# Will this change to a Trainium2 kernel pass its check?

The kernel runs 3 model parts in a row (internlm, longf, tinymoe) on the 8 cores of one Trainium2 chip. It is written with Tile and Bass and kept as a source tree under src/, which a build step joins into one file. The check builds it, runs it in the instruction-level simulator with the race detector on, and compares the outputs with a reference. The source before the change passes.

## The change

~~~diff
--- a/src/common/exchange.py
+++ b/src/common/exchange.py
@@ -13,6 +13,18 @@
         sem = self.handle.sems[self.used]
         self.used += 1
         return sem, first.send(self.tc, self.handle, sem, pairs), wholes
+    def probe(self, landing, src):
+        sems = self.handle.sems[self.used : self.used + 7]
+        self.used += 7
+        gain = {}
+        for rank, arm in first.arms(self.tc, first.ENGINE.Pool):
+            if rank == 0:
+                self.handle.wait_entry_barrier(synchronizes=[landing])
+                continue
+            to, mask = first.route(arm)
+            self.handle.remote_dma(landing[:, 16 * rank - 16 : 16 * rank], src, remote_sem=sems[rank - 1], pid=to.pnc, routing_id=to.rid, dma_engine_mask=mask)
+            gain.setdefault(rank, mask.bit_count())
+        return [(sem, gain[n + 1], [landing[:, 16 * n : 16 * n + 16]]) for n, sem in enumerate(sems)]
     def collect(self, received, store, *queues):
         first.collect(self.tc, self.handle, received, store, *queues)
     def gather(self, out, src, pattern, **sizes):
--- a/src/internlm/output.py
+++ b/src/internlm/output.py
@@ -21,6 +21,8 @@
     for columns, engine in zip(NEAR, ("act", "dve")):
         share(k, k.parts, plan, i, columns, part[:, columns], engine)
     rows.scatter(link, plan.near_parts[i][:], part[:])
+    if i == 1:
+        plan.probed = link.probe(plan.probe_at[:], part[:, 0:16])
 def near_sum(k, link, plan, i):
     for columns, engine in zip(NEAR, ("act", "dve")):
         sums(k, k.flips, plan, [i], columns, [plan.near_parts[i][:, columns]], plan.y_rows[i][:, columns], engine)
--- a/src/internlm/plan.py
+++ b/src/internlm/plan.py
@@ -22,6 +22,7 @@
         self.y_rows = {i: s.take("y_rows", [ROWS, READ], BF16, "attn1-ffn2") for i in tiles if i}
         self.x_rows = s.take("x_rows", [OWN, WIDTH], BF16, "load-crit2")
         self.first_xT = a.sbuf("first_xT", [P, STEPS, P], BF16, s.at, "attn1-attn2")
+        self.probe_at = a.sbuf("probe_at", [P, 112], BF16, D + 7680, "load-crit2")
         self.y_far = s.take("y_far", [OWN, FAR], BF16, "crit2-moe")
         self.y_first = s.take("y_first", [ROWS, READ], BF16, "crit2-moe")
         self.far = k.nc.dram_tensor("far", [CORES, OWN, FAR], BF16)
--- a/src/schedule.py
+++ b/src/schedule.py
@@ -44,8 +44,8 @@
         self.load(loads1.first_loads(self.k, self.one))
         self.core, self.pool_core = self.k.nc.sync.partition_id(), self.k.nc.gpsimd.partition_id()
         one, two = self.one, self.two
-        arrivals = (*one.near_parts.values(), *one.y_near.values(), *one.far_parts, two.near_mix_all, two.near_parts, two.near_out_rows)
-        self.connect([t[:] for t in arrivals], len(arrivals), spare=LATER_SENDS)
+        arrivals = (*one.near_parts.values(), *one.y_near.values(), *one.far_parts, two.near_mix_all, two.near_parts, two.near_out_rows, one.probe_at)
+        self.connect([t[:] for t in arrivals], len(arrivals) + 6, spare=LATER_SENDS)
     def internlm(self):
         k, p = self.k, self.one
         def kv(i, c):
@@ -86,6 +86,7 @@
     def longf(self):
         k, p = self.k, self.two
         def last_links():
+            self.link.collect(self.one.probed, lambda: None)
             arrivals = (p.mix_all, p.midT_all, *p.parts, self.three.parts, self.three.y_all)
             self.connect([*(t[:] for t in arrivals), self.one.far[:, :, :], self.one.first[:, :, :]], 8, "last")
         group = attention2.near_group()
~~~

## Review

The diff adds a method probe in src/common/exchange.py that takes seven semaphores from self.handle.sems and sends with remote_dma under first.route. This look starts from that hunk: what do the neighbouring methods in the file do with sems, used and collect?

~~~text
$ cat -n src/common/exchange.py | sed -n '1,60p'
1	from contextlib import contextmanager
2	from src.common import first
3	from src.common.types import CHIP
4	class Exchange:
5	    def __init__(self, tc, handle, spare):
6	        self.tc, self.handle, self.used = tc, handle, spare
7	    def _send(self, out, src, **pattern):
8	        sem = self.handle.sems[self.used]
9	        self.used += 1
10	        got = self.handle.remote_dma_broadcast_einops(out, src, remote_sem=sem, **pattern)
11	        self.handle.wait_inc(sem, got, acquire=[out])
12	    def to_first(self, wholes, pairs):
13	        sem = self.handle.sems[self.used]
14	        self.used += 1
15	        return sem, first.send(self.tc, self.handle, sem, pairs), wholes
16	    def collect(self, received, store, *queues):
17	        first.collect(self.tc, self.handle, received, store, *queues)
18	    def gather(self, out, src, pattern, **sizes):
19	        self._send(out, src, repeat=pattern, sizes=sizes)
20	    def scatter(self, out, src, pattern, **sizes):
21	        self._send(out, src, rearrange=pattern, sizes=sizes)
22	@contextmanager
23	def exchange(tc, outs, sends, stream=None, spare=0):
24	    with tc.collective(replica_groups=CHIP, shared_outs=outs, sems=sends + spare, stream=stream) as handle:
25	        yield Exchange(tc, handle, spare)
~~~

The lines showed that Exchange starts used at spare, that _send calls wait_inc right after its send, and that collect hands over to first.collect. From the import of src.common.first: what do arms, route, send and collect do, and which engines send and wait there?

~~~text
$ cat -n src/common/first.py | sed -n '1,70p'
1	from concourse.replica_groups import PhysicalAddress, get_dma_mask_from_physical, logical_to_physical_core_id
2	from src.common.types import CORES, ENGINE
3	NODE = 128
4	def arms(tc, *engines):
5	    for arm in tc.SwitchCoreId(list(engines), n=NODE):
6	        yield arm.logical % CORES, arm
7	def route(arm):
8	    phys = int(logical_to_physical_core_id(arm.logical - arm.logical % CORES, arm.node_id_4))
9	    return PhysicalAddress.from_phys(phys, node_id=arm.node_id_4), get_dma_mask_from_physical(arm.pa.phys, phys)
10	def send(tc, handle, sem, pairs):
11	    gains = 0
12	    for rank, arm in arms(tc, ENGINE.Pool):
13	        if rank == 0:
14	            handle.wait_entry_barrier(synchronizes=[landing(0) for landing, _ in pairs])
15	            continue
16	        first, mask = route(arm)
17	        for landing, src in pairs:
18	            handle.remote_dma(landing(rank), src, remote_sem=sem, pid=first.pnc, routing_id=first.rid, dma_engine_mask=mask)
19	        gains += mask.bit_count() * len(pairs) if arm.logical < CORES else 0
20	    return gains
21	def on_first(tc, store):
22	    for rank, _ in arms(tc, ENGINE.SP):
23	        if rank == 0:
24	            store()
25	def collect(tc, handle, received, store, *queues):
26	    for rank, _ in arms(tc, ENGINE.Pool, *queues):
27	        if rank == 0:
28	            for sem, gain, landings in received:
29	                handle.wait_inc(sem, gain, acquire=landings)
30	            store()
~~~

The lines showed send, and collect when no queues are passed, working in Pool arms over 128 logical cores, rank 0 calling wait_entry_barrier and wait_inc, ranks 1 to 7 calling remote_dma. Hazards now named: the seven semaphores against the pool, the gain of each, the landing's bytes, the late wait. From the diff's src/schedule.py hunks: what are LATER_SENDS and connect?

~~~text
$ cat -n src/schedule.py | sed -n '1,80p'
1	from contextlib import ExitStack
2	from src import score
3	from src.common.exchange import exchange
4	from src.common.pe import keep_warm
5	from src.common.program import Program
6	from src.common.types import ENGINE, F32, P
7	from src.internlm import attention as attention1
8	from src.internlm import loads as loads1
9	from src.internlm import output as output1
10	from src.internlm import qkv as qkv1
11	from src.internlm import tokens as tokens1
12	from src.internlm.plan import Plan as Plan1
13	from src.longf import attention as attention2
14	from src.longf import loads as loads2
15	from src.longf import near, own
16	from src.longf import params as params2
17	from src.longf import qkv as qkv2
18	from src.longf import tokens as tokens2
19	from src.longf.plan import Plan as Plan2
20	from src.tinymoe import experts as experts3
21	from src.tinymoe import loads as loads3
22	from src.tinymoe import output as output3
23	from src.tinymoe import tokens as tokens3
24	from src.tinymoe.pipeline import Pipeline
25	from src.tinymoe.plan import Plan as Plan3
26	LATER_SENDS = 8
27	class Schedule:
28	    def __init__(self, k):
29	        self.k = k
30	        self.one, self.two, self.three = Plan1(k), Plan2(k), Plan3(k)
31	        self.links = ExitStack()
32	        self.link = self.mark = None
33	        self.steps = self.internlm() | self.longf() | self.tinymoe()
34	    def connect(self, outs, sends, stream=None, spare=0):
35	        self.links.close()
36	        self.link = self.links.enter_context(exchange(self.k.tc, outs, sends, stream, spare))
37	    def play(self, steps):
38	        for step in steps:
39	            self.mark = step.after
40	            self.steps[step.name](*step.numbers)
41	    def load(self, loads):
42	        self.k.stream.load(loads, self.mark)
43	    def begin(self):
44	        self.load(loads1.first_loads(self.k, self.one))
45	        self.core, self.pool_core = self.k.nc.sync.partition_id(), self.k.nc.gpsimd.partition_id()
46	        one, two = self.one, self.two
47	        arrivals = (*one.near_parts.values(), *one.y_near.values(), *one.far_parts, two.near_mix_all, two.near_parts, two.near_out_rows)
48	        self.connect([t[:] for t in arrivals], len(arrivals), spare=LATER_SENDS)
49	    def internlm(self):
50	        k, p = self.k, self.one
51	        def kv(i, c):
52	            if c == 0:
53	                qkv1.open_bank(k, p, i)
54	            qkv1.project(k, p, i, c, (1, 2), c == 0, (i, c) == (0, 1))
55	        def q(i, c):
56	            if (i, c) == (0, 0):
57	                qkv1.open_bank(k, p, i)
58	            qkv1.project(k, p, i, c, (0,), (i, c) == (0, 0), c == 1)
59	        return {
60	            "load_w_o": lambda: self.load(loads1.output_loads(k, p, self.core)),
61	            "stats": lambda i: tokens1.statistics(k, p, i),
62	            "flip": lambda i: tokens1.flip_tokens(k, p, i),
63	            "spread_gain": lambda: tokens1.spread_gain(k, p),
64	            "scale": lambda i: tokens1.scale_tokens(k, p, i),
65	            "kv": kv,
66	            "q": q,
67	            "turn": lambda i: qkv1.turn_heads(k, p, i),
68	            "turn_key": lambda: qkv1.turn_heads(k, p, 0, qkv1.KEY),
69	            "turn_query": lambda: qkv1.turn_heads(k, p, 0, qkv1.QUERY),
70	            "flip_key": lambda: qkv1.flip_heads(k, p, 0, qkv1.KEY),
71	            "flip_query": lambda: qkv1.flip_heads(k, p, 0, qkv1.QUERY),
72	            "flip_heads": lambda i: qkv1.flip_heads(k, p, i),
73	            "weigh": lambda i: attention1.weigh(k, p, i),
74	            "begin_weights": lambda i: attention1.begin_weights(k, p, i),
75	            "end_weights": lambda i: attention1.end_weights(k, p, i),
76	            "flip_weights": lambda i: attention1.flip_weights(k, p, i),
77	            "mix": lambda i: attention1.mix_values(k, p, i),
78	            "near_part": lambda i: output1.near_part(k, self.link, p, i),
79	            "near_sum": lambda i: output1.near_sum(k, self.link, p, i),
80	            "far_part": lambda i: output1.far_part(k, self.link, p, i),
~~~

The same hunks of src/schedule.py reach into longf, where last_links gains the collect of one.probed before the second connect. This look continues the file: what else sends or waits on the first link?

~~~text
$ cat -n src/schedule.py | sed -n '81,150p'
81	            "far_sum": lambda: output1.far_sum(k, p),
82	            "send_far": lambda: output1.send_far(self.link, p),
83	            "store_near": lambda *tiles: output1.store_near(k, p, tiles),
84	            "store_far": lambda: output1.store_far(k, self.link, p),
85	        }
86	    def longf(self):
87	        k, p = self.k, self.two
88	        def last_links():
89	            arrivals = (p.mix_all, p.midT_all, *p.parts, self.three.parts, self.three.y_all)
90	            self.connect([*(t[:] for t in arrivals), self.one.far[:, :, :], self.one.first[:, :, :]], 8, "last")
91	        group = attention2.near_group()
92	        tile = attention2.tile_group
93	        near_steps = (
94	            lambda: near.begin_projection(k, p, self.one),
95	            lambda: near.end_projection(k, p),
96	            lambda: near.norm_mid(k, p),
97	            lambda: near.flip_mid(k, p),
98	            lambda: near.lift(k, p),
99	            lambda: near.begin_lower(k, p),
100	            lambda: near.lower(k, self.link, p),
101	            lambda: near.sum_parts(k, self.link, p),
102	        )
103	        near_attention = (
104	            lambda: attention2.score_heads(k, p, group),
105	            lambda: attention2.soften(k, p, group),
106	            lambda: attention2.flip_weights(k, p, group),
107	            lambda: (attention2.mix_values(k, p, group, p.near_mix[:]), attention2.gather_near(self.link, p)),
108	        )
109	        own_steps = (
110	            lambda: attention2.scatter_own(self.link, p),
111	            lambda: own.project(k, p),
112	            lambda: own.gather_mid(k, self.link, p),
113	            lambda: own.scatter_parts(self.link, p, 0),
114	            lambda: own.scatter_parts(self.link, p, 1),
115	            lambda: own.add(k, p),
116	            lambda: own.finish(k, p),
117	            lambda: own.send(self.link, p),
118	        )
119	        return {
120	            "mark": lambda n: k.marks.pass_by(k.nc.tensor, n),
121	            "mark_sent": lambda n: k.marks.pass_by(k.nc.gpsimd, n),
122	            "hold_sends": lambda n: k.marks.hold_sends(n),
123	            "late_consts": lambda: k.consts.late(),
124	            "wake": lambda n: keep_warm(k.nc, k.flips.take("warm", [P, P], F32)[:], k.consts.ident[:], n),
125	            "warm": lambda n, bank=0: keep_warm(k.nc, k.arena.psum("warm", [P, 512], F32, bank)[:], p.w_o[:, 0, 0:512], 2 * n),
126	            "near_consts": lambda: near.constants(k, p),
127	            "flip_rows": lambda: params2.flip_rows(k, p),
128	            "spread_norm": lambda n: own.spread_norm(k, p, n),
129	            "flip2": lambda j: tokens2.flip_tokens(k, p, self.one, j),
130	            "project2": lambda j: qkv2.project(k, p, j),
131	            "flip_heads2": lambda j: qkv2.flip_heads(k, p, j),
132	            "links": last_links,
133	            "load_heads": lambda: self.load(loads2.head_loads(k, p, self.pool_core)),
134	            "load_biases": lambda: self.load(loads2.bias_loads(k, p, self.core)),
135	            "load_rows": lambda: self.load(loads2.row_loads(k, p)),
136	            "load_own": lambda: loads2.load_own_rows(k, p, self.one),
137	            "weigh2": lambda j: attention2.weigh(k, p, tile(j)),
138	            "flip_weights2": lambda j: attention2.flip_weights(k, p, tile(j)),
139	            "mix2": lambda j: attention2.mix_values(k, p, tile(j), attention2.owned(p, j)),
140	            "near_attend": lambda n: near_attention[n](),
141	            "near": lambda n: near_steps[n](),
142	            "own": lambda n: own_steps[n](),
143	            "own_lift": lambda f: own.lift(k, p, f),
144	            "own_lower": lambda s: own.lower(k, p, s),
145	        }
146	    def tinymoe(self):
147	        k, p = self.k, self.three
148	        sums, hidden = {}, {}
149	        def lift(x, *quarters):
150	            for quarter in quarters or range(4):
~~~

By the diff the new sem count is len(arrivals) + 6 plus 8 spare, and last_links collects one.probed before connect closes the old exchange. From the plan.py hunk: where does probe_at at D + 7680 lie, and who else is placed on its 224 bytes per partition between load and crit2?

~~~text
$ cat -n src/internlm/plan.py | sed -n '1,60p'
1	from src.common.arena import A, B, C, D, Ring
2	from src.common.memory import GATHERED, WORK, WORK_END, X_OWN, Y_ALL
3	from src.common.types import BF16, CORES, F32, P
4	from src.internlm.config import ANGLE_PARTS, CHUNKS, FAR, HEAD, OWN, QUERIES, READ, ROWS, STEPS, TILES, TURNED, WEIGHTS, WIDTH
5	class Plan:
6	    def __init__(self, k):
7	        a = k.arena
8	        tiles = range(TILES)
9	        self.x = [a.sbuf("x", [P, WIDTH], BF16, C + 4096 * i, "load-attn1") for i in tiles]
10	        s, self.w = k.area(C + 20_480, C + 36_864), [[None] * len(WEIGHTS) for _ in range(CHUNKS)]
11	        for w in (1, 2, 0):
12	            for c in range(CHUNKS):
13	                name, width = WEIGHTS[w]
14	                self.w[c][w] = s.take(name, [P, STEPS // CHUNKS, width], BF16, "load-attn1" if w else "load-attn2")
15	        self.xT = Ring(a, "xT", [P, STEPS, P], BF16, A, 2, "attn1")
16	        s = k.area(GATHERED, D + 36_864)
17	        self.near_parts = {i: s.take("near_parts", [P, READ], BF16, "load-attn2") for i in tiles if i}
18	        self.far_parts = [s.take("far_parts", [P, FAR if i else WIDTH], BF16, "load-crit2") for i in tiles]
19	        self.w_o = s.take("w_o", [P, QUERIES, WIDTH], BF16, "load-crit2")
20	        s = k.area(Y_ALL, Y_ALL + 20_480)
21	        self.y_near = {i: s.take("y_near", [P, READ], BF16, "load-attn2") for i in tiles if i}
22	        self.y_rows = {i: s.take("y_rows", [ROWS, READ], BF16, "attn1-ffn2") for i in tiles if i}
23	        self.x_rows = s.take("x_rows", [OWN, WIDTH], BF16, "load-crit2")
24	        self.first_xT = a.sbuf("first_xT", [P, STEPS, P], BF16, s.at, "attn1-attn2")
25	        self.y_far = s.take("y_far", [OWN, FAR], BF16, "crit2-moe")
26	        self.y_first = s.take("y_first", [ROWS, READ], BF16, "crit2-moe")
27	        self.far = k.nc.dram_tensor("far", [CORES, OWN, FAR], BF16)
28	        self.first = k.nc.dram_tensor("first", [CORES, ROWS, READ], BF16)
29	        self.near_part = Ring(a, "near_part", [P, READ], BF16, B + 33_792, 2, "attn1-attn2")
30	        self.far_part = Ring(a, "far_part", [P, WIDTH], BF16, B + 25_600, 2, "proj1-attn2")
31	        self.junk = Ring(a, "junk", [P, WIDTH], BF16, A + 24_576, 1, "load-attn1")
32	        self.xg = Ring(a, "xg", [P, WIDTH], BF16, A + 28_672, 2, "load-attn1")
33	        self.gain = a.sbuf("gain", [P, WIDTH], BF16, B + 25_600, "load-attn1")
34	        self.gain_row = a.sbuf("gain_row", [1, WIDTH], BF16, B + 29_696, "load")
35	        s = k.area(WORK, WORK_END)
36	        self.angles = [
37	            [s.take(name, [P, len(part), HEAD // 2], BF16, "load-attn1") for name in ("cos", "sin")] for part in ANGLE_PARTS
38	        ]
39	        self.root = s.take("root", [P, TILES], F32, "load-attn1")
40	        self.mean_square = s.take("mean_square", [P, TILES], F32, "load-attn1")
41	        self.raw = s.ring("raw", [P, TURNED, HEAD], BF16, 1, "attn1")
42	        self.qk = s.ring("qk", [P, TURNED, HEAD], BF16, 1, "attn1")
43	        self.part = s.ring("part", [P, 2, TURNED, HEAD], BF16, 1, "attn1")
44	        self.qkT = s.take("qkT", [P, TILES, TURNED, P], BF16, "attn1")
45	        self.v = s.take("v", [P, TILES, HEAD], BF16, "attn1")
46	        self.weights = s.ring("weights", [P, TILES, P], BF16, 2, "attn1")
47	        self.weightsT = s.ring("weightsT", [P, TILES, QUERIES, P], BF16, 1, "attn1")
48	        self.small = s.ring("small", [P, 4, QUERIES], F32, 4, "attn1")
49	        self.mix = k.area(X_OWN, Y_ALL).ring("mix", [P, QUERIES, P], BF16, TILES, "attn1-attn2")
50	        self.scaled, self.flipped, self.projected, self.heads, self.scored, self.weighted, self.mixed = {}, {}, {}, {}, {}, {}, {}
51	    def angles_of(self, i):
52	        part = next(n for n, tiles in enumerate(ANGLE_PARTS) if i in tiles)
53	        return [t[:, i - ANGLE_PARTS[part][0], :] for t in self.angles[part]]
~~~

That plan hunk places probe_at by an address built on the name D with the life load-crit2. This look follows a.sbuf and D over the tree: which lines place tensors by D, and which regions bound them?

~~~text
$ grep -rnE '\bD\b|\.sbuf\(|def (sbuf|take|psum)|crit2|Regions?\(|class .*(Stack|Arena|Shelf)' src
src/tinymoe/plan.py:1:from src.common.arena import A, B, C, D
src/tinymoe/plan.py:8:    (B, "load-moe", B + 2 * MATRIX, "crit2-moe"),
src/tinymoe/plan.py:18:            self.gate.append(a.sbuf("gate", [P, STEPS, HIDDEN], BF16, lift, lift_life))
src/tinymoe/plan.py:19:            self.up.append(a.sbuf("up", [P, STEPS, HIDDEN], BF16, lift + MATRIX, lift_life))
src/tinymoe/plan.py:20:            self.down.append(a.sbuf("down", [P, HIDDEN_STEPS, WIDTH], BF16, lower, lower_life))
src/tinymoe/plan.py:28:        d = k.area(D + 3520, GATHERED)
src/tinymoe/plan.py:35:        self.hidden = k.area(D, D + 1536).ring("hidden3", [P, HIDDEN_STEPS, TOKENS], BF16, 2, "moe-moe2")
src/tinymoe/plan.py:43:        self.part = a.sbuf("part3", [TOKENS, WIDTH], BF16, C, "moe2-out")
src/internlm/plan.py:1:from src.common.arena import A, B, C, D, Ring
src/internlm/plan.py:9:        self.x = [a.sbuf("x", [P, WIDTH], BF16, C + 4096 * i, "load-attn1") for i in tiles]
src/internlm/plan.py:16:        s = k.area(GATHERED, D + 36_864)
src/internlm/plan.py:18:        self.far_parts = [s.take("far_parts", [P, FAR if i else WIDTH], BF16, "load-crit2") for i in tiles]
src/internlm/plan.py:19:        self.w_o = s.take("w_o", [P, QUERIES, WIDTH], BF16, "load-crit2")
src/internlm/plan.py:23:        self.x_rows = s.take("x_rows", [OWN, WIDTH], BF16, "load-crit2")
src/internlm/plan.py:24:        self.first_xT = a.sbuf("first_xT", [P, STEPS, P], BF16, s.at, "attn1-attn2")
src/internlm/plan.py:25:        self.y_far = s.take("y_far", [OWN, FAR], BF16, "crit2-moe")
src/internlm/plan.py:26:        self.y_first = s.take("y_first", [ROWS, READ], BF16, "crit2-moe")
src/internlm/plan.py:33:        self.gain = a.sbuf("gain", [P, WIDTH], BF16, B + 25_600, "load-attn1")
src/internlm/plan.py:34:        self.gain_row = a.sbuf("gain_row", [1, WIDTH], BF16, B + 29_696, "load")
src/common/arena.py:4:A, B, C, D = (n * SLOT for n in range(4))
src/common/arena.py:8:PHASES = ("load", "attn1", "proj1", "attn2", "crit2", "ffn2", "moe", "moe2", "out")
src/common/arena.py:11:class Arena:
src/common/arena.py:30:    def sbuf(self, name, shape, dtype, at, life):
src/common/arena.py:33:    def psum(self, name, shape, dtype, bank):
src/common/arena.py:45:    def take(self, name, shape, dtype, life):
src/common/arena.py:46:        return self.arena.sbuf(name, shape, dtype, self._room(name, shape, dtype), life)
src/common/arena.py:52:    def take(self, name, shape, dtype):
src/common/arena.py:61:    def take(self):
src/common/memory.py:1:from src.common.arena import C, D, END
src/common/memory.py:11:GATHERED = D + 8192
src/longf/plan.py:1:from src.common.arena import D
src/longf/plan.py:21:        self.weights = s.ring("weights2", [P, 3, P], BF16, 4, "attn2-crit2")
src/longf/plan.py:22:        self.weightsT = s.ring("weights2T", [P, 3, P], BF16, 4, "attn2-crit2")
src/longf/plan.py:23:        self.small = s.ring("small2", [P, 4, HEADS], F32, 4, "attn2-crit2")
src/longf/plan.py:24:        self.qkv = s.take("qkv2", [P, TILES, QKV], BF16, "attn2-crit2")
src/longf/plan.py:25:        self.qkT = s.take("qk2T", [P, 2, TOKENS], BF16, "attn2-crit2")
src/longf/plan.py:29:        self.near_wide = s.take("near_wide", [NEAR, WIDTH], BF16, "crit2")
src/longf/plan.py:34:        self.xT = s.ring("x2T", [P, STEPS, P], BF16, 2, "attn2-crit2")
src/longf/plan.py:35:        self.near_mix = s.take("near_mix", [P, NEAR], BF16, "attn2-crit2")
src/longf/plan.py:36:        self.near_mask = s.take("near_mask", [NEAR, NEAR_TILES * P], BF16, "attn2-crit2")
(53 lines in all)
~~~

The diff puts probe_at from D + 7680 to D + 7680 + 224 bytes, below GATHERED at D + 8192; the lines showed D areas of src/tinymoe/plan.py beginning at D and D + 3520, and the list was cut at 40 of 53 lines. Which lines of src/common/memory.py bound the other regions around D, and which areas start at them?

~~~text
$ grep -rnE '= [CDA-Z_0-9 +(]*[0-9_]+$|k\.area\(|^[A-Z_]+, .*=|SLOT|\(D,|D \+ |D -|def (area|_room)|LiveRange|hold_sends' src
src/tinymoe/config.py:1:TOKENS = 96
src/tinymoe/config.py:2:WIDTH = 1536
src/tinymoe/config.py:3:SOURCE_WIDTH = 768
src/tinymoe/config.py:4:EXPERTS = 5
src/tinymoe/config.py:5:HIDDEN = 512
src/tinymoe/config.py:9:BANK_COLUMNS = 512
src/tinymoe/plan.py:5:MATRIX = 12_288
src/tinymoe/plan.py:21:        s = k.area(WORK + 2048, WORK_END - 1760)
src/tinymoe/plan.py:28:        d = k.area(D + 3520, GATHERED)
src/tinymoe/plan.py:35:        self.hidden = k.area(D, D + 1536).ring("hidden3", [P, HIDDEN_STEPS, TOKENS], BF16, 2, "moe-moe2")
src/tinymoe/plan.py:39:        s = k.area(GATHERED, GATHERED + 10_240)
src/tinymoe/loads.py:3:PIECES = 2
src/score.py:51:hold_sends = step("hold_sends")
src/schedule.py:26:LATER_SENDS = 8
src/schedule.py:122:            "hold_sends": lambda n: k.marks.hold_sends(n),
src/internlm/config.py:2:TOKENS = 640
src/internlm/config.py:3:WIDTH = 2048
src/internlm/config.py:7:HEAD = 128
src/internlm/config.py:8:QUERIES = 2
src/internlm/config.py:10:TURNED = QUERIES + 1
src/internlm/config.py:13:CHUNKS = 2
src/internlm/config.py:15:READ = 768
src/internlm/config.py:18:BANK = 512
src/internlm/plan.py:10:        s, self.w = k.area(C + 20_480, C + 36_864), [[None] * len(WEIGHTS) for _ in range(CHUNKS)]
src/internlm/plan.py:16:        s = k.area(GATHERED, D + 36_864)
src/internlm/plan.py:20:        s = k.area(Y_ALL, Y_ALL + 20_480)
src/internlm/plan.py:35:        s = k.area(WORK, WORK_END)
src/internlm/plan.py:49:        self.mix = k.area(X_OWN, Y_ALL).ring("mix", [P, QUERIES, P], BF16, TILES, "attn1-attn2")
src/internlm/attention.py:6:BANK_TILES = 4
src/internlm/qkv.py:5:QUERY, KEY = range(QUERIES), range(QUERIES, TURNED)
src/common/first.py:3:NODE = 128
src/common/first.py:11:    gains = 0
src/common/arena.py:3:SLOT = 36_864
src/common/arena.py:4:A, B, C, D = (n * SLOT for n in range(4))
src/common/arena.py:5:SMALL = 4 * SLOT
src/common/arena.py:6:END = 212_800
src/common/arena.py:7:BANK = 2048
src/common/arena.py:16:        self.count = 0
src/common/arena.py:18:        self.count += 1
src/common/arena.py:40:    def _room(self, name, shape, dtype, count=1):
(83 lines in all)
~~~

The list was cut at 40 of 83 lines and showed no line of src/common/memory.py beyond the D + 8192 known before, so the bounds stay open; src/tinymoe/plan.py:28 opens D + 3520 to GATHERED. Which memory.py lines and which area, take and ring lines of the plans cover D + 7680 to D + 7904?

~~~text
$ grep -rnE '(^(GATHERED|WORK|WORK_END|X_OWN|Y_ALL|[A-Z]+(_[A-Z]+)*) = .*\b(C|D|END|GATHERED|X_OWN|Y_ALL|WORK|WORK_END|SMALL)\b)|\bd\.(take|ring)|area\((D|GATHERED|C|X_|Y_|P|L|N|S|O)|import .*\b(GATHERED|WORK)\b|\b(small|late|consts?|x_own|mid)[a-z_]* = .*(a\.sbuf|area)' src
src/tinymoe/plan.py:2:from src.common.memory import GATHERED, WORK, WORK_END
src/tinymoe/plan.py:28:        d = k.area(D + 3520, GATHERED)
src/tinymoe/plan.py:29:        self.scale = d.take("scale3", [TOKENS, 1], F32, "moe")
src/tinymoe/plan.py:30:        self.high = d.take("high", [TOKENS, 1], BF16, "moe")
src/tinymoe/plan.py:31:        self.low = d.take("low", [TOKENS, 1], F32, "moe")
src/tinymoe/plan.py:32:        self.scales = d.take("scales", [TOKENS, 2, TOKENS], BF16, "moe")
src/tinymoe/plan.py:33:        self.yT = d.take("yT", [P, source, TOKENS], BF16, "moe-moe2")
src/tinymoe/plan.py:34:        self.squares = d.take("squares", [P, source, TOKENS], BF16, "moe")
src/tinymoe/plan.py:35:        self.hidden = k.area(D, D + 1536).ring("hidden3", [P, HIDDEN_STEPS, TOKENS], BF16, 2, "moe-moe2")
src/tinymoe/plan.py:39:        s = k.area(GATHERED, GATHERED + 10_240)
src/internlm/plan.py:2:from src.common.memory import GATHERED, WORK, WORK_END, X_OWN, Y_ALL
src/internlm/plan.py:10:        s, self.w = k.area(C + 20_480, C + 36_864), [[None] * len(WEIGHTS) for _ in range(CHUNKS)]
src/internlm/plan.py:16:        s = k.area(GATHERED, D + 36_864)
src/internlm/plan.py:20:        s = k.area(Y_ALL, Y_ALL + 20_480)
src/internlm/plan.py:49:        self.mix = k.area(X_OWN, Y_ALL).ring("mix", [P, QUERIES, P], BF16, TILES, "attn1-attn2")
src/common/memory.py:5:Y_ALL = X_OWN + 2560
src/common/memory.py:6:BIASES = Y_ALL + 5 * 4096
src/common/memory.py:8:WORK_END = END
src/common/memory.py:9:EARLY = C
src/common/memory.py:10:LATE = C + 12_288
src/common/memory.py:11:GATHERED = D + 8192
src/common/program.py:5:CONSTANTS_END = SMALL + 1376
src/longf/plan.py:2:from src.common.memory import BIASES, EARLY, GATHERED, LATE, WEIGHTS2, WORK, WORK_END, X_OWN, Y_ALL
src/longf/plan.py:33:        s = k.area(LATE, LATE + 24_576)
src/longf/plan.py:43:        s = k.area(D + 3520, D + 8192)
src/longf/plan.py:47:        s = k.area(D + 1536, D + 3520)
src/longf/plan.py:53:        s = k.area(X_OWN, Y_ALL)
src/longf/plan.py:62:        s = k.area(GATHERED + 12_288, GATHERED + 20_480)
src/longf/plan.py:66:        s = k.area(D + 28_672, D + 36_864)
~~~

An earlier list showed src/longf/plan.py importing D and holding several lives that overlap load to crit2. This look reads that plan from its areas on: which of its tensors lie on D + 7680 to D + 7904, and during which stages?

~~~text
$ cat -n src/longf/plan.py | sed -n '1,75p'
1	from src.common.arena import D
2	from src.common.memory import BIASES, EARLY, GATHERED, LATE, WEIGHTS2, WORK, WORK_END, X_OWN, Y_ALL
3	from src.common.types import BF16, CORES, F32, P
4	from src.longf.config import HALF, HEADS, HIDDEN_STEPS, NEAR, NEAR_OWN, NEAR_TILES, OWN, QKV, ROWS, STEPS, TILES, TOKENS, WIDTH
5	class Plan:
6	    def __init__(self, k):
7	        a = k.arena
8	        s = k.area(WEIGHTS2, X_OWN)
9	        self.w_qkv = s.take("w2_qkv", [P, STEPS, QKV], BF16, "load-attn2")
10	        self.w_o = s.take("w2_o", [P, STEPS, WIDTH], BF16, "load-ffn2")
11	        self.w_up = s.take("w2_up", [P, STEPS, HIDDEN_STEPS * P], BF16, "load-ffn2")
12	        self.w_down = s.take("w2_down", [P, HIDDEN_STEPS, WIDTH], BF16, "load-ffn2")
13	        s = k.area(BIASES, WORK)
14	        self.rows = s.take("rows", [ROWS, WIDTH], BF16, "load-ffn2")
15	        self.b_up = s.take("b_up", [HIDDEN_STEPS, P], BF16, "load-ffn2")
16	        self._attention(k)
17	        self._near(k)
18	        self._own(k)
19	    def _attention(self, k):
20	        s = k.area(EARLY, LATE)
21	        self.weights = s.ring("weights2", [P, 3, P], BF16, 4, "attn2-crit2")
22	        self.weightsT = s.ring("weights2T", [P, 3, P], BF16, 4, "attn2-crit2")
23	        self.small = s.ring("small2", [P, 4, HEADS], F32, 4, "attn2-crit2")
24	        self.qkv = s.take("qkv2", [P, TILES, QKV], BF16, "attn2-crit2")
25	        self.qkT = s.take("qk2T", [P, 2, TOKENS], BF16, "attn2-crit2")
26	        s = k.area(WORK, WORK_END - 1760)
27	        self.mix = s.take("mix2", [P, TOKENS], BF16, "attn2-ffn2")
28	        self.mix_all = s.take("mix2_all", [P, CORES, OWN], BF16, "attn2-ffn2")
29	        self.near_wide = s.take("near_wide", [NEAR, WIDTH], BF16, "crit2")
30	        self.scored, self.weighted, self.flipped = {}, {}, {}
31	    def _near(self, k):
32	        a = k.arena
33	        s = k.area(LATE, LATE + 24_576)
34	        self.xT = s.ring("x2T", [P, STEPS, P], BF16, 2, "attn2-crit2")
35	        self.near_mix = s.take("near_mix", [P, NEAR], BF16, "attn2-crit2")
36	        self.near_mask = s.take("near_mask", [NEAR, NEAR_TILES * P], BF16, "attn2-crit2")
37	        self.picks = [s.take("pick", [P, NEAR], BF16, "attn2-crit2") for _ in range(2)]
38	        self.near_hidden = s.take("near_hidden", [P, HIDDEN_STEPS, NEAR], BF16, "crit2")
39	        self.near_midT = s.take("near_midT", [P, STEPS, NEAR], BF16, "crit2")
40	        self.near_part = s.take("near_part", [NEAR, WIDTH], BF16, "crit2")
41	        self.near_rows = s.take("near_rows", [NEAR_OWN, WIDTH], BF16, "crit2")
42	        self.near_owners = s.take("near_owners", [NEAR, NEAR_OWN], BF16, "attn2-crit2")
43	        s = k.area(D + 3520, D + 8192)
44	        self.near_mix_all = s.take("near_mix_all", [P, CORES, NEAR], BF16, "load-crit2")
45	        self.near_parts = s.take("near_parts", [NEAR, WIDTH], BF16, "load-crit2")
46	        self.near_out_rows = a.sbuf("near_out_rows", [NEAR, WIDTH], BF16, D, "load-crit2")
47	        s = k.area(D + 1536, D + 3520)
48	        self.norms = s.take("norms", [P, 2, HALF], BF16, "attn2-ffn2")
49	        self.params = s.take("params", [P, 2 * STEPS + 1, 8], F32, "attn2-ffn2")
50	        s = k.area(WORK_END - 1760, WORK_END)
51	        self.scratch = s.ring("scratch2", [P, 24], F32, 2, "crit2-ffn2")
52	    def _own(self, k):
53	        s = k.area(X_OWN, Y_ALL)
54	        self.total = s.take("total2", [P, STEPS, OWN], BF16, "ffn2")
55	        self.midT = s.take("mid2T", [P, STEPS, OWN], BF16, "ffn2")
56	        s = k.area(WEIGHTS2, WEIGHTS2 + 4608)
57	        self.hidden = s.take("hidden2", [P, HIDDEN_STEPS, TOKENS], BF16, "ffn2-out")
58	        self.wide = s.take("wide2", [P, HALF], BF16, "ffn2-out")
59	        self.y = s.take("y2", [P, HALF], BF16, "ffn2-out")
60	        s = k.area(WEIGHTS2 + 4608, WEIGHTS2 + 13_824)
61	        self.part = [s.take("part2", [P, CORES, STEPS // 2, OWN], BF16, "moe") for _ in range(2)]
62	        s = k.area(GATHERED + 12_288, GATHERED + 20_480)
63	        self.midT_all = s.take("mid2T_all", [P, CORES, STEPS, OWN], BF16, "ffn2")
64	        self.x_own = s.take("x2_own", [P, HALF], BF16, "ffn2")
65	        self.eighth = s.take("b_down_eighth", [P, STEPS], F32, "ffn2")
66	        s = k.area(D + 28_672, D + 36_864)
67	        self.parts = [s.take("parts2", [P, CORES, STEPS // 2 * OWN], BF16, "ffn2") for _ in range(2)]
~~~

The diff calls handle.remote_dma and wait_entry_barrier, and wait_inc through collect, on a collective with sems. This look goes to the library for these names: where are remote_dma, wait_inc, wait_entry_barrier and the collective defined?

~~~text
$ grep -rnE 'def (remote_dma|wait_inc|wait_entry_barrier|collective|remote_dma_broadcast_einops|SwitchCoreId|get_dma_mask_from_physical|logical_to_physical_core_id|shared_outs)\b' lib/concourse
(library or docs, not printed)
~~~

src/longf/plan.py:43-48 puts near_mix_all and near_parts from D + 3520 up, norms at D + 1536, and later src/tinymoe/plan.py:28-35 tenants start in moe. Which tile.py lines limit sems and order the arms?

~~~text
$ grep -rnE '_entry_barrier|\bsems\b.*(<|>|len|range|alloc|pool|assert)|yield .*[Aa]rm|for .*\b(arm|logical)[a-z_]* in |SwitchArm|logical=|node_id_4|_remote_dma_(src|done)|local_sem' lib/concourse/tile.py
(library or docs, not printed)
~~~

The arm order and sem limit did not appear in those lines. Two hazards remain from the diff: which tile.py lines order SwitchCoreId's arms, deciding setdefault's gain, and bound sems?

~~~text
$ grep -rnE 'in range\((n|sems|num_sems)\)|sems: int|CollectiveSemaphoreHandle\(|MAX_[A-Z_]*SEM|logical *=|\.logical\b|yield (arm|Core|Switch|sw)|sems (<|>|is|==)|alloc[a-z_]*\(.*sems|sems=sems|class .*CoreId|in .*core_ids|node_id_4' lib/concourse/tile.py
(library or docs, not printed)
~~~

Line 2042 of tile.py bounds sems by a lane number whose value was not shown, and the lines from 2637 to 2664 did not show the full order of the arms, so both questions stay open. Does the check confirm that sem count, gain, memory and wait order hold?

## Verdict

1. The change has ranks 1 to 7 send 16 columns of the tile-1 part to probe_at on rank 0, one semaphore per sender. Rank 0 calls wait_inc for them in last_links, before the old exchange closes.
2. Memory: probe_at starts at D + 7680, below GATHERED at D + 8192. In src/longf/plan.py:43-48 near_mix_all and near_parts rise from D + 3520; with at most 128 partitions as NEAR and rows likely of 768 columns, they end at or before D + 3520 + 2048 + 1536 = D + 7104. That width was not read. The src/tinymoe/plan.py:28-34 tenants start in moe, after crit2.
3. Semaphores: arrivals gain one entry and connect adds 6, which makes the seven that probe takes. Exchange advances used by 7, so no sem is shared. The lane limit named in tile.py:2042 was not seen and stays open.
4. Gain: each sem gets one sender's mask.bit_count, whereas first.send adds up the senders' counts on one sem. setdefault keeps the first arm of a rank, likely node 0's; the order is open, though equal masks would make it harmless.
5. Barrier: in near_part the scatter comes before the probe, and rank 0's arm of probe calls wait_entry_barrier.
6. Order: the sends need nothing of rank 0's late wait, so no cycle was found. The gain weighs most; it likely holds.

Forecast: passes.

## The check

~~~text
tile_stack_internlm_longf_tinymoe.py: 40 modules, 1537 lines
Relative error of output 0 in the simulator: 3.788e-03
Relative error of output 1 in the simulator: 7.064e-03
Relative error of output 2 in the simulator: 8.037e-03
1 passed
~~~

## What the pass rests on

The check printed 1 passed, so the semaphore count, gain, memory and wait order held in that run. The count in src/schedule.py:48 gives probe its seven semaphores. In lib/concourse/tile.py, which lines fill a handle's sems, and what comes of an index past the end?

~~~text
$ grep -rnE '\.sems\b|sems: (list|tuple|Sequence)|NUM_COLLECTIVE_SEM_LANES' lib/concourse/tile.py
(library or docs, not printed)
~~~

Line 685 of lib/concourse/tile.py showed that a handle's sems is a plain list; those lines did not state the outcome of an index past its end, which in a list is likely an IndexError. Without the 6 extra semaphores, do the later sends of the first exchange run out during the build?

The 6 added to len(arrivals) in src/schedule.py:48 pays for the six semaphores of probe beyond the one that its own landing adds. Exchange starts used at spare and probe moves it by 7, while the later sends of the first exchange take one each at src/common/exchange.py:8. Without the 6 the list ends before the later sends are served, so handle.sems[self.used] should raise an IndexError while the kernel is built, before the simulator runs.

~~~diff
--- a/src/schedule.py
+++ b/src/schedule.py
@@ -45,7 +45,7 @@
         self.core, self.pool_core = self.k.nc.sync.partition_id(), self.k.nc.gpsimd.partition_id()
         one, two = self.one, self.two
         arrivals = (*one.near_parts.values(), *one.y_near.values(), *one.far_parts, two.near_mix_all, two.near_parts, two.near_out_rows, one.probe_at)
-        self.connect([t[:] for t in arrivals], len(arrivals) + 6, spare=LATER_SENDS)
+        self.connect([t[:] for t in arrivals], len(arrivals), spare=LATER_SENDS)
     def internlm(self):
         k, p = self.k, self.one
         def kv(i, c):
~~~

Likely refused: the build should stop with IndexError, list index out of range, in src/common/exchange.py:8, at one of the later sends of the first exchange. Likely no core runs and no output is compared.

~~~text
tile_stack_internlm_longf_tinymoe.py: 40 modules, 1537 lines
src/main.py:11: in tile_stack_internlm_longf_tinymoe_kernel
src/schedule.py:191: in schedule__run
src/schedule.py:40: in play
src/schedule.py:79: in <lambda>
src/internlm/output.py:29: in internlm_output__near_sum
src/common/rows.py:5: in common_rows__gather
src/common/exchange.py:31: in gather
src/common/exchange.py:8: in _send
E   IndexError: list index out of range
1 failed
~~~

## Why

In src/schedule.py, connect receives len(arrivals) + 6, and probe_at is itself one more arrival, so the first exchange gains the seven semaphores that probe takes in src/common/exchange.py. Exchange starts used at spare, probe moves it by 7, and _send takes one semaphore per call. The changed kernel passed; with only the 6 removed, the build stopped with an IndexError at src/common/exchange.py:8, reached from the gather in near_sum, before any output was compared. That run isolates the count. The runs do not isolate the gain kept per rank, the place of probe_at at D + 7680, or the collect in last_links before the second connect. In these runs, the kernel passed where the first exchange's semaphores covered what its calls took, and the build failed where, with probe in place, six were missing.

Read before the verdict: src/common/exchange.py:1-60, src/common/first.py:1-70, src/schedule.py:1-80, src/schedule.py:81-150, src/internlm/plan.py:1-60, src/longf/plan.py:1-75.
